# Will this change to a Trainium2 kernel pass its check?

The kernel runs 3 model parts in a row (electra, cnx2, lstm) on the 8 cores of one Trainium2 chip. It is written with Tile and Bass and kept as a source tree under src/, which a build step joins into one file. The check builds it, runs it in the instruction-level simulator with the race detector on, and compares the outputs with a reference. The source before the change passes.

## The change

~~~diff
--- a/src/lstm/chunks.py
+++ b/src/lstm/chunks.py
@@ -12,7 +12,7 @@
         return self.rows == BATCH
     def tile(self, kit, name):
         return kit.tile(f"{name}{self.q}")
-CHUNKS = [Chunk(q, first, steps) for q, (first, steps) in enumerate(((0, 4), (4, 4), (8, 2), (10, 1), (11, 1)))]
-LANDING = (0, 1, 0, 2, 1)
+CHUNKS = [Chunk(q, first, steps) for q, (first, steps) in enumerate(((0, 4), (4, 4), (8, 3), (11, 1)))]
+LANDING = (0, 1, 0, 2)
 PIECES = sorted({c.piece for c in CHUNKS})
 
--- a/src/lstm/leave.py
+++ b/src/lstm/leave.py
@@ -7,9 +7,11 @@
 def total(kit, psum, ex, c):
     nc, parts, y2 = kit.nc, c.parts(kit), c.tile(kit, "y2_")
     ps = psum.tile([P, 512], F32, name="y2_ps", tag="one")
+    out = ps[0 : c.rows, 0:CELLS]
+    nc.tensor.matmul(out, lhsT=kit.tile(f"pick{c.piece}")[:], rhs=kit.norm8[:, 2, :], start=True, stop=False)
     for r in range(8):
-        nc.tensor.matmul(ps[0 : c.rows, 0:CELLS], lhsT=tables.columns_of(kit, c.piece, r), rhs=parts[:, r * CELLS : (r + 1) * CELLS], start=r == 0, stop=r == 7)
-    nc.vector.tensor_tensor(y2[:], ps[0 : c.rows, 0:CELLS], c.tile(kit, "base")[:], ALU.add)
+        nc.tensor.matmul(out, lhsT=tables.columns_of(kit, c.piece, r), rhs=parts[:, r * CELLS : (r + 1) * CELLS], start=False, stop=r == 7)
+    nc.vector.tensor_tensor(y2[:], out, c.tile(kit, "o_in")[:], ALU.add)
     ex.gather((landing(kit, c), y2[:], "R (g i) c -> S (R i) (g c)", dict(i=c.piece)))
 def store(kit, c):
     kit.store(kit.outs[2][c.start : c.start + c.rows, :], landing(kit, c))
--- a/src/lstm/mlp.py
+++ b/src/lstm/mlp.py
@@ -9,18 +9,16 @@
         for k in range(K):
             nc.tensor.matmul(out, lhsT=kit.w_mup[:, k, m * P : (m + 1) * P], rhs=h[:, :, k, :], start=k == 0, stop=k == K - 1)
         nc.scalar.activation(hid[:, m, :], ps[:, 0 : c.rows], ACT.Relu, bias=kit.l_col("b_mup", m), scale=1.0)
-def down(kit, psum, ex, c):
-    (narrow if c.narrow else wide)(kit, psum, ex, c)
-def wide(kit, psum, ex, c):
+def down(kit, psum, ex, c, n):
     nc, hid, part = kit.nc, c.tile(kit, "m_hid"), c.tile(kit, "part_out")
-    for n in range(DIM // WIDTH):
-        ps = psum.tile([P, 512], F32, name="mdown_ps", tag="one")
-        for k in range(KH):
-            nc.tensor.matmul(ps[0 : c.rows, :], lhsT=hid[:, k, :], rhs=kit.w_mdown[:, k, n * WIDTH : (n + 1) * WIDTH], start=k == 0, stop=k == KH - 1)
-        copy = nc.vector.tensor_copy if n % 2 else nc.scalar.copy
-        copy(part[0 : c.rows, n * WIDTH : (n + 1) * WIDTH], ps[0 : c.rows, :])
-    ex.scatter((c.parts(kit), part[0 : c.rows, :], "R (S i) c -> S (R i) c", dict(i=c.piece)))
-def narrow(kit, psum, ex, c):
+    ps = psum.tile([P, 512], F32, name="mdown_ps", tag="one")
+    for k in range(KH):
+        nc.tensor.matmul(ps[0 : c.rows, :], lhsT=hid[:, k, :], rhs=kit.w_mdown[:, k, n * WIDTH : (n + 1) * WIDTH], start=k == 0, stop=k == KH - 1)
+    copy = nc.vector.tensor_copy if n % 2 else nc.scalar.copy
+    copy(part[0 : c.rows, n * WIDTH : (n + 1) * WIDTH], ps[0 : c.rows, :])
+    if n == THIRDS - 1:
+        ex.scatter((c.parts(kit), part[0 : c.rows, :], "R (S i) c -> S (R i) c", dict(i=c.piece)))
+def down_at_once(kit, psum, ex, c):
     nc, hid, part = kit.nc, c.tile(kit, "m_hid"), c.tile(kit, "part_out")
     rows, half = slice(0, THIRDS * BATCH), WIDTH // 2
     for i in range(2):
--- a/src/lstm/norm.py
+++ b/src/lstm/norm.py
@@ -16,7 +16,6 @@
     mid, h = tile("n_mid", CELLS), c.tile(kit, "normed")[:]
     nc.vector.scalar_tensor_tensor(mid, v[:], both[:, 0:1], vectors[:, 0, :], ALU.subtract, ALU.mult)
     nc.vector.scalar_tensor_tensor(h, mid, var, vectors[:, 1, :], ALU.mult, ALU.add)
-    nc.vector.tensor_tensor(c.tile(kit, "base")[:], v[:], vectors[:, 2, :], ALU.add)
 def turned(kit, psum, ex, c):
     nc, n, h, out = kit.nc, c.rows, c.tile(kit, "normed"), c.tile(kit, "hT_out")
     ident = kit.ident[0:n, 0:n]
--- a/src/lstm/pipeline.py
+++ b/src/lstm/pipeline.py
@@ -5,12 +5,12 @@
 GAPS = {
     0: [("fill", 1, 0), ("load", 0)], 1: [("fill", 1, 1), ("load", 1)], 2: [("fill", 2, 0), ("load", 2)], 3: [("fill", 2, 1), ("load", 3)],
     4: [("project", 0), ("load", 4)], 5: [("fill", 3, 0), ("norm", 0), ("load", 5)], 6: [("turn", 0), ("fill", 3, 1), ("load", 6)],
-    7: [("up", 0), ("old", 1, 0)], 8: [("project", 1), ("old", 1, 1)], 9: [("down", 0), ("norm", 1), ("old", 0, 0)],
-    10: [("turn", 1), ("project", 2), ("total", 0), ("old", 0, 1)], 11: [("up", 1), ("project", 3), ("norm", 2)],
+    7: [("up", 0), ("old", 1, 0)], 8: [("project", 1), ("down", 0, 0), ("old", 1, 1)], 9: [("down", 0, 1), ("norm", 1), ("old", 0, 0)],
+    10: [("turn", 1), ("down", 0, 2), ("old", 0, 1)], 11: [("project", 2), ("up", 1)],
 }
 TAIL = [
-    ("turn", 2), ("down", 1), ("norm", 3), ("project", 4), ("store", 0), ("turn", 3), ("up", 2), ("total", 1), ("norm", 4), ("down", 2), ("up", 3),
-    ("down", 3), ("store", 1), ("turn", 4), ("total", 2), ("total", 3), ("store", 2), ("up", 4), ("down", 4), ("total", 4), ("store", 3), ("store", 4),
+    ("norm", 2), ("project", 3), ("down", 1, 0), ("turn", 2), ("down", 1, 1), ("norm", 3), ("down", 1, 2), ("turn", 3), ("up", 2), ("total", 0), ("store", 0),
+    ("down", 2, 0), ("down", 2, 1), ("down", 2, 2), ("up", 3), ("down", 3), ("total", 1), ("store", 1), ("total", 2), ("total", 3), ("store", 2), ("store", 3),
 ]
 class Pipeline:
     def __init__(self, kit, work, psum, ex, stream):
@@ -36,8 +36,8 @@
         norm.turned(self.kit, self.psum, self.ex, CHUNKS[q])
     def up(self, q):
         mlp.up(self.kit, self.psum, CHUNKS[q])
-    def down(self, q):
-        mlp.down(self.kit, self.psum, self.ex, CHUNKS[q])
+    def down(self, q, *third):
+        (mlp.down if third else mlp.down_at_once)(self.kit, self.psum, self.ex, CHUNKS[q], *third)
     def total(self, q):
         leave.total(self.kit, self.psum, self.ex, CHUNKS[q])
     def store(self, q):
--- a/src/lstm/plan.py
+++ b/src/lstm/plan.py
@@ -18,12 +18,12 @@
         Buffer("l_b_o", [1, CELLS], BF, "start", "tail"),
         Buffer("w_mup", [P, K, HID], BF, "enter", "tail"),
         Buffer("w_mdown", [P, KH, DIM], BF, "enter", "tail"),
-        Buffer("norm8", [8, 3, CELLS], BF, "start", "conv1"),
+        Buffer("norm8", [8, 3, CELLS], BF, "start", "tail"),
     ]
     for n in PIECES:
         out += [
-            Buffer(f"pick{n}", [8, 8 * n], BF, "conv1", "conv1"),
-            Buffer(f"vectors{n}", [8 * n, 3, CELLS], BF, "conv1", "tail"),
+            Buffer(f"pick{n}", [8, 8 * n], BF, "conv1", "tail"),
+            Buffer(f"vectors{n}", [8 * n, 2, CELLS], BF, "conv1", "tail"),
             Buffer(f"spread{n}", [8 * n, 15 * n], BF, "conv1", "tail"),
             Buffer(f"mean{n}", [8 * n, 8 * n], F32, "conv1", "tail"),
         ]
@@ -35,7 +35,6 @@
             Buffer(f"o_out{q}", [P, CELLS], F32, "steps", "tail"),
             Buffer(f"normed{q}", [c.rows, CELLS], BF, "steps", "tail"),
             Buffer(f"o_in{q}", [c.rows, CELLS], F32, "start", "tail"),
-            Buffer(f"base{q}", [c.rows, CELLS], F32, "steps", "tail"),
             Buffer(f"y2_{q}", [c.rows, CELLS], BF, "steps", "tail"),
             Buffer(f"hT_out{q}", [P, K, c.piece], BF, "steps", "tail"),
             Buffer(f"hT_in{q}", [P, 8, K, c.piece], BF, "start", "tail"),
--- a/src/lstm/project.py
+++ b/src/lstm/project.py
@@ -1,32 +1,20 @@
-from src.common.kit import ALU, F32, P
+from src.common.kit import F32, P
 from src.lstm.config import BATCH, CELLS, K, THIRDS, state_column
 def run(kit, psum, ex, c):
-    (narrow if c.narrow else wide)(kit, psum, ex, c)
-def state(kit, step, k):
-    col = state_column(k)
-    return kit.trail[:, step, col : col + BATCH]
-def wide(kit, psum, ex, c):
-    out = c.tile(kit, "o_out")[0 : c.rows, :]
+    nc, out, x = kit.nc, c.tile(kit, "o_out"), c.tile(kit, "x_cols")
     ps = psum.tile([P, 512], F32, name="proj_ps", tag="one")
-    rows = [ps[st * BATCH : (st + 1) * BATCH, 0:CELLS] for st in range(c.steps)]
-    for st in range(c.steps):
-        kit.nc.tensor.matmul(rows[st], lhsT=kit.ones_row[:, 0:BATCH], rhs=kit.l_b_o[:], start=True, stop=False)
+    width = CELLS // THIRDS if c.narrow else CELLS
+    tiles = [(c.first, slice(j * width, (j + 1) * width)) for j in range(THIRDS)] if c.narrow else [(c.first + st, slice(0, CELLS)) for st in range(c.steps)]
+    band = lambda i: slice(i * BATCH, (i + 1) * BATCH)
+    for i, (step, cols) in enumerate(tiles):
+        nc.tensor.matmul(ps[band(i), 0:width], lhsT=kit.ones_row[:, 0:BATCH], rhs=kit.l_b_o[:, cols], start=True, stop=False)
+        nc.tensor.matmul(ps[band(i), 0:width], lhsT=kit.ident[band(i), band(i)], rhs=x[band(i), 0:width], start=False, stop=False)
     for k in range(K):
-        for st in range(c.steps):
-            kit.nc.tensor.matmul(rows[st], lhsT=state(kit, c.first + st, k), rhs=kit.l_w_o[:, k, :], start=False, stop=k == K - 1)
-    kit.nc.vector.tensor_tensor(out, ps[0 : c.rows, 0:CELLS], c.tile(kit, "x_cols")[0 : c.rows, :], ALU.add)
-    ex.scatter((c.tile(kit, "o_in")[:], out, "R (S i) c -> S (R i) c", dict(i=c.piece)))
-def narrow(kit, psum, ex, c):
-    n = CELLS // THIRDS
-    part, cols = slice(0, THIRDS * BATCH), [slice(j * n, (j + 1) * n) for j in range(THIRDS)]
-    out, x = c.tile(kit, "o_out")[part, 0:n], c.tile(kit, "x_cols")[part, 0:n]
-    ps = psum.tile([P, 512], F32, name="proj_ps", tag="one")
-    rows = [ps[j * BATCH : (j + 1) * BATCH, 0:n] for j in range(THIRDS)]
-    for j in range(THIRDS):
-        kit.nc.tensor.matmul(rows[j], lhsT=kit.ones_row[:, 0:BATCH], rhs=kit.l_b_o[:, cols[j]], start=True, stop=False)
-    for k in range(K):
-        for j in range(THIRDS):
-            kit.nc.tensor.matmul(rows[j], lhsT=state(kit, c.first, k), rhs=kit.l_w_o[:, k, cols[j]], start=False, stop=k == K - 1)
-    kit.nc.vector.tensor_tensor(out, ps[part, 0:n], x, ALU.add)
-    ex.scatter((c.tile(kit, "o_in")[:], out, "R (n S i) c -> S (R i) (n c)", dict(n=THIRDS, i=c.piece)))
+        for i, (step, cols) in enumerate(tiles):
+            at = state_column(k)
+            nc.tensor.matmul(ps[band(i), 0:width], lhsT=kit.trail[:, step, at : at + BATCH], rhs=kit.l_w_o[:, k, cols], start=False, stop=k == K - 1)
+    all_rows = slice(0, len(tiles) * BATCH)
+    nc.scalar.copy(out[all_rows, 0:width], ps[all_rows, 0:width])
+    form, sizes = ("R (n S i) c -> S (R i) (n c)", dict(n=THIRDS, i=c.piece)) if c.narrow else ("R (S i) c -> S (R i) c", dict(i=c.piece))
+    ex.scatter((c.tile(kit, "o_in")[:], out[all_rows, 0:width], form, sizes))
 
--- a/src/lstm/tables.py
+++ b/src/lstm/tables.py
@@ -16,12 +16,10 @@
     nc.tensor.transpose(ps[0:8, 0:m], core[0:m, :], ident)
     nc.vector.tensor_copy(kit.tile(f"pick{n}")[:], ps[0:8, 0:m])
 def vectors(kit, psum, n):
-    m, wide = 8 * n, 2 * CELLS
-    for lo in (0, wide):
-        cols = min(3 * CELLS, lo + wide) - lo
-        ps = psum.tile([P, 512], F32, name="norm8_ps", tag="one")
-        kit.nc.tensor.matmul(ps[0:m, 0:cols], lhsT=kit.tile(f"pick{n}")[:], rhs=kit.norm8[:].rearrange("r v c -> r (v c)")[:, lo : lo + cols], start=True, stop=True)
-        kit.nc.scalar.copy(kit.tile(f"vectors{n}")[:].rearrange("p v c -> p (v c)")[:, lo : lo + cols], ps[0:m, 0:cols])
+    m, cols = 8 * n, 2 * CELLS
+    ps = psum.tile([P, 512], F32, name="norm8_ps", tag="one")
+    kit.nc.tensor.matmul(ps[0:m, 0:cols], lhsT=kit.tile(f"pick{n}")[:], rhs=kit.norm8[:, 0:2, :].rearrange("r v c -> r (v c)"), start=True, stop=True)
+    kit.nc.scalar.copy(kit.tile(f"vectors{n}")[:].rearrange("p v c -> p (v c)"), ps[0:m, 0:cols])
 def columns_of(kit, n, r):
     return kit.tile(f"spread{n}")[:, 7 * n - n * r : 15 * n - n * r]
 
--- a/src/schedule.py
+++ b/src/schedule.py
@@ -59,6 +59,7 @@
     ffn.up(kit, psum)
     taps.build(kit, 0, range(3, 6))
     ffn.down(kit, work, psum)
+    stream.run(cnx2_load.rest(kit))
     electra_out.send(kit, ex)
 def second_layer(kit, ex, work, psum, stream):
     nc = kit.nc
@@ -82,7 +83,7 @@
         warm.spin(kit, psum, 6)
         up.run(kit, work, psum, b)
         stream.hold(kit.tile(f"hid{b}")[0:1, 0, 0:16])
-        stream.run(lstm_load.drive(kit, 3) + lstm_load.projection(kit) if b else lstm_load.drive(kit, 0, 1))
+        stream.run(lstm_load.drive(kit, 2, 3) if b else lstm_load.drive(kit, 0, 1))
         down.partial(kit, work, psum, ex, b)
         if b == 0:
             taps.build(kit, 1, range(3, 5))
@@ -100,7 +101,7 @@
                 cnx2_out.turned(kit, ex, half)
         if b == 0:
             stream.hold(kit.u1[0:1, 5, 0:16])
-            stream.run(cnx2_load.rest(kit) + lstm_load.drive(kit, 2))
+            stream.run(lstm_load.projection(kit))
     cnx2_out.rows(kit, psum, ex)
 def third_layer(kit, ex, work, psum, stream):
     psum.use(gates_a=[0, 1], gates_b=[2, 3], one=[4, 5, 6])
~~~

## Review

The diff alters chunks, projection, norm tables, pipeline order and the stream order of weight loads. In which order are the loads, holds and zones run?

~~~text
$ cat -n src/schedule.py | sed -n '1,80p'
1	from concourse import bass, mybir
2	from src.common import consts, warm, zone
3	from src.common.arena import Arena
4	from src.common.exchange import Exchange
5	from src.common.kit import BF, Kit
6	from src.common.psum import Banks
7	from src.common.stream import Stream
8	from src.electra import attention, ffn, load as electra_load, mix, out as electra_out, plan as electra_plan, qkv
9	from src.cnx2 import down, enter, load as cnx2_load, out as cnx2_out, plan as cnx2_plan, taps, up
10	from src.cnx2.config import BLOCKS, HALO, HALVES, KD, MAIN, WINDOW
11	from src.cnx2.conv import Conv, send
12	from src.lstm import load as lstm_load, plan as lstm_plan, start, tables
13	from src.electra.config import HEAD, OWN
14	from src.lstm import gates
15	from src.lstm.chunks import CHUNKS, LANDING, PIECES
16	from src.lstm.config import DIM, KIN, TRAIL
17	from src.lstm.pipeline import Pipeline
18	ENGINES = {getattr(mybir.EngineType, x) for x in ("PE", "Activation", "DVE", "Pool", "SP")}
19	def run(tc, ins, outs):
20	    kit = Kit(tc, ins, outs)
21	    ex = Exchange(kit, 48)
22	    with tc.tile_pool(name="arena", bufs=1) as pool, tc.tile_pool(name="work", bufs=2) as work, tc.tile_pool(name="banks", bufs=1, space=bass.MemoryType.PSUM) as banks:
23	        kit.sb = Arena(pool, consts.buffers() + electra_plan.buffers() + cnx2_plan.buffers() + lstm_plan.buffers())
24	        psum = Banks(banks)
25	        zone.lay_out(kit, heads=HEAD, own=OWN, blocks=KD * MAIN, width=KD * WINDOW, trail=TRAIL)
26	        ex.landing("zone", "size_in0", "size_in1", "y1T_in")
27	        ex.landing(*[f"part_in{i}" for i in set(LANDING)], *[f"{name}{c.q}" for c in CHUNKS for name in ("o_in", "hT_in")])
28	        ex.landing_in_dram("y0_d", [640, 512], BF)
29	        ex.landing_in_dram("y1_d", [384, 768], BF)
30	        for c in CHUNKS[:-1]:
31	            ex.landing_in_dram(f"y2_d{c.q}", [c.rows, DIM], BF)
32	        with ex.open(), tc.manual_schedule(engines=ENGINES):
33	            stream = Stream(kit)
34	            first_layer(kit, ex, work, psum, stream)
35	            second_layer(kit, ex, work, psum, stream)
36	            third_layer(kit, ex, work, psum, stream)
37	def first_layer(kit, ex, work, psum, stream):
38	    stream.run(electra_load.first(kit))
39	    consts.build(kit)
40	    psum.use(one=[0, 1, 2, 3, 4, 5, 6])
41	    warm.spin(kit, psum, 8)
42	    columns = [electra_load.vectors(kit), cnx2_load.vectors(kit), lstm_load.vectors(kit)]
43	    stream.run(columns[0].loads("act"))
44	    everyones, own = lstm_load.small(kit)
45	    stream.run(columns[1].loads("pool") + columns[2].loads("pool"))
46	    stream.run(electra_load.own_rows(kit) + electra_load.rest(kit) + cnx2_load.gains(kit) + everyones + lstm_load.back(kit, 0, 1))
47	    qkv.run(kit, psum)
48	    psum.use(two=[0, 2], mix=[4], low=[6], high=[7])
49	    attention.run(kit, work, psum)
50	    psum.use(one=[0, 1, 2, 3, 4, 5, 6])
51	    mix.send(kit, ex)
52	    stream.hold(kit.mix_in[0:1, 0, 0:16])
53	    stream.run(electra_load.last(kit) + cnx2_load.first(kit) + own + lstm_load.back(kit, 2, 3))
54	    for c in columns[1:]:
55	        c.turn(psum)
56	    taps.build(kit, 0, range(3))
57	    warm.spin(kit, psum, 6)
58	    mix.run(kit, work, psum)
59	    ffn.up(kit, psum)
60	    taps.build(kit, 0, range(3, 6))
61	    ffn.down(kit, work, psum)
62	    electra_out.send(kit, ex)
63	def second_layer(kit, ex, work, psum, stream):
64	    nc = kit.nc
65	    psum.use(one=[0, 1, 2], sum=[3, 6], two=[4], small=[6])
66	    enter.run(kit, psum)
67	    conv = Conv(kit, psum, 0)
68	    for half in HALVES:
69	        conv.run(half)
70	    for b in range(BLOCKS):
71	        send(kit, work, psum, ex, b, conv)
72	        if b == 0:
73	            enter.residual(kit, 0, kit.taken0, 0, WINDOW, masked=True)
74	            taps.build(kit, 1, range(2))
75	            taps.build(kit, 1, range(2, 3), nc.scalar)
76	        else:
77	            down.keep_full(kit, 0, totals)
78	            enter.residual(kit, 1, [kit.x1_full[:, a, :] for a in range(KD)], HALO, MAIN)
79	            for n in PIECES:
80	                tables.build(kit, work, psum, n)
~~~

Lines 22 to 62 of src/schedule.py showed the arena, the landings and the first layer's order of loads and holds, and named Arena at line 23 as the object that places the buffers. How does Arena place tiles and which lifetimes does it accept?

~~~text
$ cat -n src/common/arena.py | sed -n '1,45p'
1	from concourse import mybir
2	STAGES = (
3	    "start", "qkv", "attend", "mix", "ffn", "enter", "conv0", "up0", "down0", "conv1", "up1", "down1", "leave", "drive", "steps", "tail",
4	)
5	ALIGN = 32
6	CAPACITY = 176 * 1024
7	class Buffer:
8	    def __init__(self, name, shape, dtype, born, dies):
9	        self.name, self.shape, self.dtype = name, list(shape), dtype
10	        self.born, self.dies = STAGES.index(born), STAGES.index(dies)
11	        size = mybir.dt.size(dtype)
12	        for d in shape[1:]:
13	            size *= d
14	        self.size, self.offset = -(-size // ALIGN) * ALIGN, None
15	def place(buffers):
16	    placed = []
17	    for b in buffers:
18	        at = 0
19	        for other in sorted(placed, key=lambda o: o.offset):
20	            together = other.born <= b.dies and b.born <= other.dies
21	            if together and at < other.offset + other.size and other.offset < at + b.size:
22	                at = other.offset + other.size
23	        b.offset = at
24	        placed.append(b)
25	    return max(b.offset + b.size for b in buffers)
26	def assign(buffers):
27	    life = lambda b: b.dies - b.born
28	    orders = (lambda b: -b.size, lambda b: -life(b) * b.size, lambda b: (-life(b), -b.size), lambda b: (b.born, -b.size), lambda b: (-b.dies, -b.size))
29	    keys = [lambda b, key=key: (life(b) < len(STAGES) - 1, key(b)) for key in orders]
30	    best = min(keys, key=lambda key: place(sorted(buffers, key=key)))
31	    top = place(sorted(buffers, key=best))
32	    need = max(sum(b.size for b in buffers if b.born <= s <= b.dies) for s in range(len(STAGES)))
33	    assert top <= CAPACITY, f"the arena needs {top} bytes a partition, {need} at the fullest stage"
34	    return top
35	class Arena:
36	    def __init__(self, pool, plans):
37	        self.pool, self.tiles = pool, {}
38	        self.plan = {b.name: b for b in plans}
39	        assert len(self.plan) == len(plans), "a name is planned twice"
40	        self.top = assign(plans)
41	    def __getitem__(self, name):
42	        if name not in self.tiles:
43	            b = self.plan[name]
44	            self.tiles[name] = self.pool.tile(b.shape, b.dtype, name=name, offset=b.offset)
45	        return self.tiles[name]
~~~

Lines 15 to 25 of src/common/arena.py showed that two buffers may share bytes when their stages do not overlap. Which tiles does rest in src/cnx2/load.py, one of the moved loads, write?

~~~text
$ cat -n src/cnx2/load.py | sed -n '1,25p'
1	import numpy as np
2	from src.common.columns import Columns
3	from src.common.kit import P, rows
4	from src.cnx2.config import BLOCKS, HALO, MAIN, WINDOW
5	def vectors(kit):
6	    ins, cols = kit.ins, Columns(kit, "c")
7	    for b in range(BLOCKS):
8	        for name in ("b_up", "grn", "b_down", "ls"):
9	            cols.add(f"{name}{b}", ins[f"cnx2_{name}{b}"])
10	        cols.add(f"taps{b}", ins[f"cnx2_taps{b}"].rearrange("j (a w) -> (j a) w", w=P))
11	    return cols
12	def whole(kit, name, src):
13	    return ("sp", kit.tile(name), [(kit.tile(name)[:], src)])
14	def weight(kit, name, b):
15	    return whole(kit, f"c_{name}{b}", kit.ins[f"cnx2_{name}{b}"].rearrange("(k p) n -> p k n", p=P))
16	def first(kit):
17	    edge = np.ones((8, WINDOW), np.float32)
18	    edge[0, :HALO] = 0.0
19	    edge[7, WINDOW - HALO :] = 0.0
20	    out = [whole(kit, "edge", kit.nc.inline_tensor(edge, name="edge_table")[rows(kit.pid, 1), :].to_broadcast([P, WINDOW])), weight(kit, "w_up", 0), weight(kit, "w_down", 0)]
21	    return out
22	def gains(kit):
23	    return [whole(kit, f"c_{name}{b}", kit.ins[f"cnx2_{name}{b}"].partition_broadcast(MAIN)) for b in range(BLOCKS) for name in ("g_a", "b_a")]
24	def rest(kit):
25	    return [weight(kit, "w_up", 1), weight(kit, "w_down", 1)]
~~~

At which stages are the buffers of src/cnx2/plan.py, among them the tiles written by rest, born and at which do they die, so that loads during ffn can be compared?

~~~text
$ cat -n src/cnx2/plan.py | sed -n '1,35p'
1	from src.common.arena import Buffer
2	from src.common.kit import BF, F32, P
3	from src.cnx2.config import BLOCKS, DIM, HID, KD, KH, MAIN, ROWS, TAPS, WIDTHS, WINDOW
4	def buffers():
5	    out = [
6	        Buffer("c_rows", [P, P], BF, "start", "mix"),
7	        Buffer("c_cols", [P, P], F32, "start", "leave"),
8	        Buffer("edge", [P, WINDOW], F32, "start", "conv0"),
9	        Buffer("u0", [P, 4, WINDOW], BF, "enter", "conv0"),
10	        Buffer("x1_full", [P, KD, WINDOW], F32, "down0", "conv1"),
11	        Buffer("y1", [MAIN, DIM], BF, "leave", "tail"),
12	        Buffer("y1T_in", [P, 8, KD, MAIN], BF, "start", "tail"),
13	        Buffer("plain", [P, KD, ROWS], F32, "up0", "down1"),
14	    ]
15	    for b in range(BLOCKS):
16	        w = WIDTHS[b]
17	        last = "leave" if b else "down1"
18	        out += [
19	            Buffer(f"c_g_a{b}", [MAIN, DIM], BF, "start", f"conv{b}"),
20	            Buffer(f"c_b_a{b}", [MAIN, DIM], BF, "start", f"conv{b}"),
21	            Buffer(f"c_w_up{b}", [P, KD, HID], BF, "enter" if b else "start", f"up{b}"),
22	            Buffer(f"c_w_down{b}", [P, KH, DIM], BF, "enter" if b else "start", f"down{b}"),
23	            Buffer(f"diag{b}", [P, KD, TAPS, P], BF, "conv0" if b else "start", f"conv{b}"),
24	            Buffer(f"bl{b}", [P, KD], F32, "enter", f"down{b}"),
25	            Buffer(f"xb{b}", [P, KD, w], F32, "enter" if b == 0 else "conv1", f"down{b}"),
26	            Buffer(f"h_out{b}", [P, KD, MAIN], BF, f"conv{b}", f"up{b}"),
27	            Buffer(f"hid{b}", [P, KH, ROWS], BF, f"up{b}", f"down{b}"),
28	            Buffer(f"scaled{b}", [P, KH, ROWS], BF, f"up{b}", f"down{b}"),
29	            Buffer(f"squares{b}", [P, KH], F32, f"up{b}", f"up{b}"),
30	            Buffer(f"size_out{b}", [1, 1], F32, f"up{b}", f"down{b}"),
31	            Buffer(f"size_in{b}", [1, 8, 1], F32, "start", "tail"),
32	            Buffer(f"y_out{b}", [P, 8, KD, w], BF, f"down{b}", last),
33	            Buffer(f"u{b + 1}", [P, KD, w], BF, f"down{b}", last),
34	        ]
35	    return out
~~~

The diff shows only parts of src/lstm/plan.py. What are the born and dies stages of its buffers?

~~~text
$ cat -n src/lstm/plan.py | sed -n '1,45p'
1	from src.common.arena import Buffer
2	from src.common.kit import BF, F32, P
3	from src.lstm.chunks import CHUNKS, LANDING, PIECES
4	from src.lstm.config import BATCH, CELLS, DIM, GATES, HID, K, KH, STEPS, TRAIL, WIDE
5	def buffers():
6	    out = [
7	        Buffer("l_rows", [P, P], BF, "start", "mix"),
8	        Buffer("l_cols", [P, P], F32, "start", "tail"),
9	        Buffer("w_back", [P, K, GATES], BF, "start", "steps"),
10	        Buffer("w_in", [P, K, GATES], BF, "start", "steps"),
11	        Buffer("b_in", [1, GATES], BF, "start", "steps"),
12	        Buffer("h0", [BATCH, DIM], BF, "start", "drive"),
13	        Buffer("c0", [BATCH, CELLS], BF, "start", "drive"),
14	        Buffer("h0T", [P, K, BATCH], BF, "start", "steps"),
15	        Buffer("cell", [P, WIDE], F32, "start", "steps"),
16	        Buffer("zone", [P, STEPS * TRAIL], BF, "start", "tail"),
17	        Buffer("l_w_o", [P, K, CELLS], BF, "enter", "tail"),
18	        Buffer("l_b_o", [1, CELLS], BF, "start", "tail"),
19	        Buffer("w_mup", [P, K, HID], BF, "enter", "tail"),
20	        Buffer("w_mdown", [P, KH, DIM], BF, "enter", "tail"),
21	        Buffer("norm8", [8, 3, CELLS], BF, "start", "conv1"),
22	    ]
23	    for n in PIECES:
24	        out += [
25	            Buffer(f"pick{n}", [8, 8 * n], BF, "conv1", "conv1"),
26	            Buffer(f"vectors{n}", [8 * n, 3, CELLS], BF, "conv1", "tail"),
27	            Buffer(f"spread{n}", [8 * n, 15 * n], BF, "conv1", "tail"),
28	            Buffer(f"mean{n}", [8 * n, 8 * n], F32, "conv1", "tail"),
29	        ]
30	    out += [Buffer(f"part_in{i}", [P, DIM], BF, "start", "tail") for i in set(LANDING)]
31	    for c in CHUNKS:
32	        q = c.q
33	        out += [
34	            Buffer(f"x_cols{q}", [P, CELLS], BF, "drive", "tail"),
35	            Buffer(f"o_out{q}", [P, CELLS], F32, "steps", "tail"),
36	            Buffer(f"normed{q}", [c.rows, CELLS], BF, "steps", "tail"),
37	            Buffer(f"o_in{q}", [c.rows, CELLS], F32, "start", "tail"),
38	            Buffer(f"base{q}", [c.rows, CELLS], F32, "steps", "tail"),
39	            Buffer(f"y2_{q}", [c.rows, CELLS], BF, "steps", "tail"),
40	            Buffer(f"hT_out{q}", [P, K, c.piece], BF, "steps", "tail"),
41	            Buffer(f"hT_in{q}", [P, 8, K, c.piece], BF, "start", "tail"),
42	            Buffer(f"m_hid{q}", [P, KH, c.rows], BF, "steps", "tail"),
43	            Buffer(f"part_out{q}", [P, DIM], BF, "steps", "tail"),
44	        ]
45	    return out
~~~

src/cnx2/plan.py showed c_w_up1 and c_w_down1 born at enter. Hazards: bytes of ffn tiles, part_in0 shared by chunks 0 and 2, engine order. How does Exchange order a remote write after the receiver's reads?

~~~text
$ cat -n src/common/exchange.py | sed -n '1,25p'
1	from contextlib import contextmanager
2	from src.common.kit import CORES
3	GROUP = [list(range(CORES))]
4	class Exchange:
5	    def __init__(self, kit, sems):
6	        self.kit, self.count, self.landings, self.cc = kit, sems, [], None
7	    def landing(self, *names):
8	        self.landings += [self.kit.sb[name] for name in names]
9	    def landing_in_dram(self, name, shape, dtype):
10	        self.kit.t[name] = self.kit.nc.dram_tensor(name, shape, dtype)[:, :]
11	        self.landings.append(self.kit.t[name])
12	    @contextmanager
13	    def open(self):
14	        with self.kit.tc.collective(replica_groups=GROUP, shared_outs=[x[:] for x in self.landings], sems=self.count) as cc:
15	            self.cc, self.free = cc, list(cc.sems)
16	            yield
17	    def _send(self, parts, form):
18	        sem, total = self.free.pop(0), 0
19	        for out, src, pattern, *sizes in parts:
20	            total += self.cc.remote_dma_broadcast_einops(out, src, remote_sem=sem, sizes=sizes[0] if sizes else None, **{form: pattern})
21	        self.cc.wait_inc(sem, total, acquire=[part[0] for part in parts])
22	    def gather(self, *parts):
23	        self._send(parts, "repeat")
24	    def scatter(self, *parts):
25	        self._send(parts, "rearrange")
~~~

src/common/exchange.py showed one fresh semaphore per send with no acknowledgement. What is the present order of the gaps, the tail and the step loop in src/lstm/pipeline.py?

~~~text
$ cat -n src/lstm/pipeline.py | sed -n '1,56p'
1	from src.common import warm
2	from src.lstm import gates, leave, load, mlp, norm, project, step
3	from src.lstm.chunks import CHUNKS
4	from src.lstm.config import FILL, STEPS
5	GAPS = {
6	    0: [("fill", 1, 0), ("load", 0)], 1: [("fill", 1, 1), ("load", 1)], 2: [("fill", 2, 0), ("load", 2)], 3: [("fill", 2, 1), ("load", 3)],
7	    4: [("project", 0), ("load", 4)], 5: [("fill", 3, 0), ("norm", 0), ("load", 5)], 6: [("turn", 0), ("fill", 3, 1), ("load", 6)],
8	    7: [("up", 0), ("old", 1, 0)], 8: [("project", 1), ("old", 1, 1)], 9: [("down", 0), ("norm", 1), ("old", 0, 0)],
9	    10: [("turn", 1), ("project", 2), ("total", 0), ("old", 0, 1)], 11: [("up", 1), ("project", 3), ("norm", 2)],
10	}
11	TAIL = [
12	    ("turn", 2), ("down", 1), ("norm", 3), ("project", 4), ("store", 0), ("turn", 3), ("up", 2), ("total", 1), ("norm", 4), ("down", 2), ("up", 3),
13	    ("down", 3), ("store", 1), ("turn", 4), ("total", 2), ("total", 3), ("store", 2), ("up", 4), ("down", 4), ("total", 4), ("store", 3), ("store", 4),
14	]
15	class Pipeline:
16	    def __init__(self, kit, work, psum, ex, stream):
17	        self.kit, self.work, self.psum, self.ex, self.stream = kit, work, psum, ex, stream
18	        self.gates, self.done = {}, 0
19	    def fill(self, q, g):
20	        if q not in self.gates:
21	            self.gates[q] = gates.open_fill(self.psum)
22	        gates.fill(self.kit, self.gates[q], q, g)
23	    def old(self, i, half):
24	        out, src = self.kit.outs[i], (self.kit.y0_d, self.kit.y1_d)[i]
25	        rows = out.shape[0] // 2
26	        self.stream.hold(self.kit.trail[0:1, self.done - 1, 32:48])
27	        self.kit.store(out[half * rows : (half + 1) * rows, :], src[half * rows : (half + 1) * rows, :])
28	    def load(self, i):
29	        self.stream.hold(self.kit.trail[0:1, self.done - 1, 32:48])
30	        self.stream.run([load.feed_forward(self.kit)[i]])
31	    def project(self, q):
32	        project.run(self.kit, self.psum, self.ex, CHUNKS[q])
33	    def norm(self, q):
34	        norm.run(self.kit, self.work, self.psum, CHUNKS[q])
35	    def turn(self, q):
36	        norm.turned(self.kit, self.psum, self.ex, CHUNKS[q])
37	    def up(self, q):
38	        mlp.up(self.kit, self.psum, CHUNKS[q])
39	    def down(self, q):
40	        mlp.down(self.kit, self.psum, self.ex, CHUNKS[q])
41	    def total(self, q):
42	        leave.total(self.kit, self.psum, self.ex, CHUNKS[q])
43	    def store(self, q):
44	        leave.store(self.kit, CHUNKS[q])
45	    def run(self):
46	        warm.spin(self.kit, self.psum, 10)
47	        for g in range(2):
48	            self.fill(0, g)
49	        for i in range(STEPS):
50	            step.run(self.kit, self.work, self.ex, self.gates[i // FILL], i)
51	            self.done = i + 1
52	            self.emit(GAPS[i])
53	        self.emit(TAIL)
54	    def emit(self, items):
55	        for name, *args in items:
56	            getattr(self, name)(*args)
~~~

src/lstm/pipeline.py line 9 ran total 0 before turn 2, while the diff puts total 0 after turn 2 and turn 3. The diff of src/lstm/leave.py shows a new opening matmul and a read of o_in. How is landing chosen and what does store read?

~~~text
$ cat -n src/lstm/leave.py | sed -n '1,15p'
1	from src.common.kit import ALU, F32, P
2	from src.lstm import tables
3	from src.lstm.chunks import CHUNKS
4	from src.lstm.config import CELLS, DIM
5	def landing(kit, c):
6	    return kit.y1T_in[0 : c.rows].rearrange("p r a t -> p (r a t)")[:, 0:DIM] if c is CHUNKS[-1] else c.tile(kit, "y2_d")
7	def total(kit, psum, ex, c):
8	    nc, parts, y2 = kit.nc, c.parts(kit), c.tile(kit, "y2_")
9	    ps = psum.tile([P, 512], F32, name="y2_ps", tag="one")
10	    for r in range(8):
11	        nc.tensor.matmul(ps[0 : c.rows, 0:CELLS], lhsT=tables.columns_of(kit, c.piece, r), rhs=parts[:, r * CELLS : (r + 1) * CELLS], start=r == 0, stop=r == 7)
12	    nc.vector.tensor_tensor(y2[:], ps[0 : c.rows, 0:CELLS], c.tile(kit, "base")[:], ALU.add)
13	    ex.gather((landing(kit, c), y2[:], "R (g i) c -> S (R i) (g c)", dict(i=c.piece)))
14	def store(kit, c):
15	    kit.store(kit.outs[2][c.start : c.start + c.rows, :], landing(kit, c))
~~~

The diff changes CHUNKS and LANDING in src/lstm/chunks.py. How are rows, start, piece, parts and narrow computed for a chunk of three steps?

~~~text
$ cat -n src/lstm/chunks.py | sed -n '1,17p'
1	from src.lstm.config import BATCH
2	class Chunk:
3	    def __init__(self, q, first, steps):
4	        self.q, self.first, self.steps = q, first, steps
5	        self.rows = steps * BATCH
6	        self.piece = self.rows // 8
7	        self.start = first * BATCH
8	    def parts(self, kit):
9	        return kit.tile(f"part_in{LANDING[self.q]}")[0 : self.rows, :]
10	    @property
11	    def narrow(self):
12	        return self.rows == BATCH
13	    def tile(self, kit, name):
14	        return kit.tile(f"{name}{self.q}")
15	CHUNKS = [Chunk(q, first, steps) for q, (first, steps) in enumerate(((0, 4), (4, 4), (8, 2), (10, 1), (11, 1)))]
16	LANDING = (0, 1, 0, 2, 1)
17	PIECES = sorted({c.piece for c in CHUNKS})
~~~

The diff removes base from src/lstm/norm.py and has total read o_in instead. What is v there and on which engines do norm and turned run?

~~~text
$ cat -n src/lstm/norm.py | sed -n '1,31p'
1	from src.common.kit import ALU, BF, F32, P
2	from src.lstm.config import CELLS, EPS, GROUP
3	def run(kit, work, psum, c):
4	    nc, v, vectors, n = kit.nc, c.tile(kit, "o_in"), kit.tile(f"vectors{c.piece}"), c.rows
5	    tile = lambda name, m: work.tile([P, m], F32, name=name)[0:n, :]
6	    six, mv, both, var = tile("n_stats", 6), tile("n_mv", 2), tile("n_both", 2), tile("n_var", 1)
7	    nc.vector.bn_stats(six, v[:])
8	    nc.vector.bn_aggr(mv, six)
9	    nc.vector.scalar_tensor_tensor(mv[:, 1:2], mv[:, 0:1], mv[:, 0:1], mv[:, 1:2], ALU.mult, ALU.add)
10	    ps = psum.tile([P, 512], F32, name="n_ps", tag="one")
11	    nc.tensor.matmul(ps[0:n, 0:2], lhsT=kit.tile(f"mean{c.piece}")[:], rhs=mv, start=True, stop=True)
12	    nc.vector.tensor_copy(both, ps[0:n, 0:2])
13	    nc.vector.scalar_tensor_tensor(var, both[:, 0:1], both[:, 0:1], both[:, 1:2], ALU.mult, ALU.subtract)
14	    nc.vector.tensor_scalar(var, var, -1.0, EPS, ALU.mult, ALU.add)
15	    nc.gpsimd.tensor_tensor(var, var, kit.minus_half[0:n, :], ALU.pow)
16	    mid, h = tile("n_mid", CELLS), c.tile(kit, "normed")[:]
17	    nc.vector.scalar_tensor_tensor(mid, v[:], both[:, 0:1], vectors[:, 0, :], ALU.subtract, ALU.mult)
18	    nc.vector.scalar_tensor_tensor(h, mid, var, vectors[:, 1, :], ALU.mult, ALU.add)
19	    nc.vector.tensor_tensor(c.tile(kit, "base")[:], v[:], vectors[:, 2, :], ALU.add)
20	def turned(kit, psum, ex, c):
21	    nc, n, h, out = kit.nc, c.rows, c.tile(kit, "normed"), c.tile(kit, "hT_out")
22	    ident = kit.ident[0:n, 0:n]
23	    ps = psum.tile([P, 1024], BF, name="turn_ps", tag="one")
24	    nc.tensor.transpose(ps[:, 0:n], h[:, 0:P], ident)
25	    for half in range(2):
26	        nc.tensor.transpose(ps[half * GROUP : (half + 1) * GROUP, P : P + n], h[:, P:CELLS], ident)
27	    nc.vector.tensor_copy(out[:, 0:8, :].rearrange("p r i -> p (r i)"), ps[:, 0:n])
28	    for half in range(2):
29	        part = slice(half * GROUP, (half + 1) * GROUP)
30	        nc.vector.tensor_copy(out[part, 8:12, :], ps[part, P : P + n].rearrange("p (j h i) -> p j h i", h=2, i=c.piece)[:, :, half, :])
31	    ex.gather((c.tile(kit, "hT_in")[:], out[:], "R p k i -> S p R k i"))
~~~

The moved load of c_w_up1 and c_w_down1 writes buffers born at enter and stands after ffn.down and before electra_out.send. Which buffers of src/electra/plan.py die at ffn, the stage before enter, and so may share bytes with c_w_up1 and c_w_down1?

~~~text
$ cat -n src/electra/plan.py | sed -n '1,32p'
1	from src.common.arena import Buffer
2	from src.common.kit import BF, F32, P
3	from src.electra.config import DIM, HEAD, HID, KD, KH, OWN, ROWS, SPREAD, TILES
4	def buffers():
5	    return [Buffer(f"x_sb{i}", [P, DIM], BF, "start", "qkv") for i in range(TILES)] + [
6	        Buffer("w_qk", [P, KD, 2 * HEAD], BF, "start", "qkv"),
7	        Buffer("w_v", [P, KD, HEAD], BF, "start", "qkv"),
8	        Buffer("b_v", [1, HEAD], BF, "start", "qkv"),
9	        Buffer("e_rows", [P, P], BF, "start", "qkv"),
10	        Buffer("e_cols", [P, P], F32, "start", "ffn"),
11	        Buffer("x_own", [OWN, DIM], BF, "start", "mix"),
12	        Buffer("e_w_o", [HEAD, 8, DIM], BF, "start", "mix"),
13	        Buffer("e_b_o", [1, DIM], BF, "start", "mix"),
14	        Buffer("e_b_down", [1, DIM], BF, "start", "ffn"),
15	        Buffer("e_g_a", [SPREAD, DIM], BF, "start", "mix"),
16	        Buffer("e_b_a", [SPREAD, DIM], BF, "start", "mix"),
17	        Buffer("e_g_m", [SPREAD, DIM], BF, "start", "ffn"),
18	        Buffer("e_b_m", [SPREAD, DIM], BF, "start", "ffn"),
19	        Buffer("e_w_up", [P, KD, HID], BF, "start", "ffn"),
20	        Buffer("e_w_down", [P, KH, DIM], BF, "start", "ffn"),
21	        Buffer("xT", [P, KD, ROWS], BF, "qkv", "qkv"),
22	        Buffer("b_q_scaled", [P, 1], F32, "qkv", "qkv"),
23	        Buffer("qT", [HEAD, ROWS], BF, "qkv", "attend"),
24	        Buffer("kT", [HEAD, ROWS], BF, "qkv", "attend"),
25	        Buffer("v", [P, TILES, HEAD], BF, "qkv", "attend"),
26	        Buffer("pT", [P, TILES, ROWS], BF, "attend", "attend"),
27	        Buffer("mix_out", [HEAD, 8, OWN], BF, "attend", "mix"),
28	        Buffer("x1", [OWN, DIM], BF, "mix", "ffn"),
29	        Buffer("x1T", [P, KD, OWN], BF, "ffn", "ffn"),
30	        Buffer("e_hid", [P, KH, OWN], BF, "ffn", "ffn"),
31	        Buffer("y0", [OWN, DIM], BF, "ffn", "tail"),
32	    ]
~~~

src/electra/plan.py lines 10, 14, 17 to 20 and 28 to 30 have the tiles that die at ffn, dead before the moved load, and y0 (line 31) lives to tail. What does mlp.up read from hT_in and what does down at once (the old narrow) do, so that the order between a peer's turn and a core's down 2 can be followed?

~~~text
$ cat -n src/lstm/mlp.py | sed -n '1,34p'
1	from src.common.kit import ACT, F32, P
2	from src.lstm.config import BATCH, DIM, K, KH, THIRDS
3	WIDTH = 512
4	def up(kit, psum, c):
5	    nc, h, hid = kit.nc, c.tile(kit, "hT_in"), c.tile(kit, "m_hid")
6	    for m in range(KH):
7	        ps = psum.tile([P, 512], F32, name="mup_ps", tag="one")
8	        out = ps[:, 0 : c.rows].rearrange("p (s i) -> p s i", i=c.piece)
9	        for k in range(K):
10	            nc.tensor.matmul(out, lhsT=kit.w_mup[:, k, m * P : (m + 1) * P], rhs=h[:, :, k, :], start=k == 0, stop=k == K - 1)
11	        nc.scalar.activation(hid[:, m, :], ps[:, 0 : c.rows], ACT.Relu, bias=kit.l_col("b_mup", m), scale=1.0)
12	def down(kit, psum, ex, c):
13	    (narrow if c.narrow else wide)(kit, psum, ex, c)
14	def wide(kit, psum, ex, c):
15	    nc, hid, part = kit.nc, c.tile(kit, "m_hid"), c.tile(kit, "part_out")
16	    for n in range(DIM // WIDTH):
17	        ps = psum.tile([P, 512], F32, name="mdown_ps", tag="one")
18	        for k in range(KH):
19	            nc.tensor.matmul(ps[0 : c.rows, :], lhsT=hid[:, k, :], rhs=kit.w_mdown[:, k, n * WIDTH : (n + 1) * WIDTH], start=k == 0, stop=k == KH - 1)
20	        copy = nc.vector.tensor_copy if n % 2 else nc.scalar.copy
21	        copy(part[0 : c.rows, n * WIDTH : (n + 1) * WIDTH], ps[0 : c.rows, :])
22	    ex.scatter((c.parts(kit), part[0 : c.rows, :], "R (S i) c -> S (R i) c", dict(i=c.piece)))
23	def narrow(kit, psum, ex, c):
24	    nc, hid, part = kit.nc, c.tile(kit, "m_hid"), c.tile(kit, "part_out")
25	    rows, half = slice(0, THIRDS * BATCH), WIDTH // 2
26	    for i in range(2):
27	        ps = psum.tile([P, 512], F32, name="mdown_ps", tag="one")
28	        for k in range(KH):
29	            for n in range(THIRDS):
30	                lo = n * WIDTH + i * half
31	                nc.tensor.matmul(ps[n * BATCH : (n + 1) * BATCH, 0:half], lhsT=hid[:, k, :], rhs=kit.w_mdown[:, k, lo : lo + half], start=k == 0, stop=k == KH - 1)
32	        copy = nc.scalar.copy if i else nc.vector.tensor_copy
33	        copy(part[rows, i * half : (i + 1) * half], ps[rows, 0:half])
34	    ex.scatter((c.parts(kit), part[rows, 0:WIDTH], "R (n S i) c -> S (R i) (n c)", dict(n=THIRDS, i=c.piece)))
~~~

Does the changed kernel race on part_in0, where chunk 2 may be written before a peer's total 0 has read chunk 0?

## Verdict

1. The change merges chunks into four, moves loads, adds matmuls for bias and residual, and puts total 0 after turn 3 and up 2 in TAIL.
2. LANDING (chunks.py 16 and the diff) gives chunks 0 and 2 the same part_in0. exchange.py 17 to 21 sends without asking receivers; wait_inc there names the send's own semaphore and its landings, and nothing in these lines reports a receiver's reads.
3. Before: pipeline.py lines 9 and 12 put total 0 ahead of turn 2. Both use PE (leave.py 11, norm.py 24 to 26), so a peer's hT_in2 arrival implied its total 0 reads were over. mlp.up reads hT_in2 (mlp.py 10) before down 2 scatters.
4. Now turn 2 precedes total 0. A core can gather all hT_in2, run up 2, its own total 0 and down 2, and scatter into a peer's part_in0 while that peer has not read chunk 0. Its own total 0 does not need the peers' total 0; store 0 awaits y2_d0 but holds back no scatter in the lines read. This race weighs most and should fire.
5. Moved loads: the tiles that die at ffn die before them (electra/plan.py 10, 14, 17 to 20 and 28 to 30) and y0 lives to tail. Buffers may share bytes only when their stages do not overlap (arena.py 15 to 25); norm8 and pick, which died at conv1 (lstm/plan.py 21 and 25), are extended to tail.
6. Open: the arena's new top, which weighs less.

Forecast: data race.

## The check

~~~text
tile_stack_electra_cnx2_lstm.py: 45 modules, 1204 lines
E   concourse.bass_interp.WorkerRaceCondition: Worker process crashed during simulation: 1 (exit code 1), 2 (exit code 1), 3 (exit code 1), 4 (exit code 1), 5 (exit code 1), 6 (exit code 1), 7 (exit code 1), 8 (exit code 1)
E   Worker 1 raised bass_rust.PsumBankConflict: PSUM bank conflict (core 0): PE WRITE(proj_ps_2112) and the earlier PE WRITE(proj_ps_2112) both use PSUM bank 4, partitions 32-63, and nothing orders them: the earlier instruction is PE instruction #2060 and engine PE is only synchronized with PE instructions through #1868. PSUM collision: two Tensor Engine matmuls from different row tiles (stationary operands at SBUF partitions 0 and 32, tiling mode 32x32) write the same PSUM bank quadrant (partitions 32-63 and 32-63) without ordering. The PE array runs different row tiles of one tiling mode concurrently; on trn2 this is NRT error 1004 (PSUM_COLLISION) at 4 or more fp32 columns per matmul and silently wrong sums at 1-2 columns. Order the two with a semaphore wait, or put them on different banks. (neuron-cc's scheduler fences such pairs, in a pass concourse does not run; Tile serializes the accesses to each PSUM bank.)
E   Prior Instruction I-2115 :  PE Matmult out=[dt.float32@proj_ps_2112_set+16384:[[512, 32], [1, 192]]] in=[dt.bfloat16@l_b_o_211_set:[[192, 1], [1, 192]], dt.bfloat16@ones_row_171_set:[[512, 1], [1, 32]]] start_tensor_calc=True stop_tensor_calc=False tile_size=(32, 32) tile_position=(0, 32) ldweights=False  layer=timed_kernel
E   Current Instruction I-2116 :  PE Matmult out=[dt.float32@proj_ps_2112_set+16384:[[512, 32], [1, 192]]] in=[dt.bfloat16@x_cols0_1484_set+6144:[[192, 32], [1, 192]], dt.bfloat16@ident_164_set+4128:[[128, 32], [1, 32]]] start_tensor_calc=False stop_tensor_calc=False tile_size=(32, 32) tile_position=(32, 32) ldweights=False  layer=timed_kernel
E   Prior WRITE AP: PhysicalAccessPattern(ap=[[512, 32], [1, 192]], offset=16384, dtype=dt.float32, dynamic_ap_info=None, memref='proj_ps_2112', memsetref='proj_ps_2112_set', shape_register=None, bass_ap=None)
E   Current WRITE AP: PhysicalAccessPattern(ap=[[512, 32], [1, 192]], offset=16384, dtype=dt.float32, dynamic_ap_info=None, memref='proj_ps_2112', memsetref='proj_ps_2112_set', shape_register=None, bass_ap=None)
E   Prior Instruction Traceback:
E     File "test_sim_stack_electra_cnx2_lstm.py", line 1161, in test_tile_stack_electra_cnx2_lstm
E       _rtest()
E     File "test_sim_stack_electra_cnx2_lstm.py", line 867, in test_tile_stack_electra_cnx2_lstm
E       _ret = tile_stack_electra_cnx2_lstm_kernel(tc, ins, outs)
E     File "src/main.py:6, in tile_stack_electra_cnx2_lstm_kernel
E       schedule__run(tc, ins, outs)
E     File "src/schedule.py:36, in schedule__run
E       schedule__third_layer(kit, ex, work, psum, stream)
E     File "src/schedule.py:110, in schedule__third_layer
E       lstm_pipeline__Pipeline(kit, work, psum, ex, stream).run()
E     File "src/lstm/pipeline.py:52, in run
E       self.emit(lstm_pipeline__GAPS[i])
E     File "src/lstm/pipeline.py:56, in emit
E       getattr(self, name)(*args)
E     File "src/lstm/pipeline.py:32, in project
E       lstm_project__run(self.kit, self.psum, self.ex, lstm_chunks__CHUNKS[q])
E     File "src/lstm/project.py:10, in lstm_project__run
E       nc.tensor.matmul(ps[band(i), 0:width], lhsT=kit.ones_row[:, 0:lstm_config__BATCH], rhs=kit.l_b_o[:, cols], start=True, stop=False)
E   Current Instruction Traceback:
E     File "test_sim_stack_electra_cnx2_lstm.py", line 1161, in test_tile_stack_electra_cnx2_lstm
E       _rtest()
E     File "test_sim_stack_electra_cnx2_lstm.py", line 867, in test_tile_stack_electra_cnx2_lstm
E       _ret = tile_stack_electra_cnx2_lstm_kernel(tc, ins, outs)
E     File "src/main.py:6, in tile_stack_electra_cnx2_lstm_kernel
E       schedule__run(tc, ins, outs)
E     File "src/schedule.py:36, in schedule__run
E       schedule__third_layer(kit, ex, work, psum, stream)
E     File "src/schedule.py:110, in schedule__third_layer
E       lstm_pipeline__Pipeline(kit, work, psum, ex, stream).run()
E     File "src/lstm/pipeline.py:52, in run
E       self.emit(lstm_pipeline__GAPS[i])
E     File "src/lstm/pipeline.py:56, in emit
E       getattr(self, name)(*args)
...
E       lstm_project__run(self.kit, self.psum, self.ex, lstm_chunks__CHUNKS[q])
E     File "src/lstm/project.py:11, in lstm_project__run
E       nc.tensor.matmul(ps[band(i), 0:width], lhsT=kit.ident[band(i), band(i)], rhs=x[band(i), 0:width], start=False, stop=False)
E   (The other workers' errors are in this exception's `raised`, and on stderr.)
1 failed
~~~

## Finding the cause

The run answered with a PsumBankConflict, not the part_in0 race: project.py lines 10 and 11 wrote partitions 32 to 63 of bank 4 from row tiles 0 and 32. What does the row tile follow from, and when do writes of two row tiles collide, by 01-tensor-engine.md?

~~~text
$ cat -n docs/trainium-docs/engines/01-tensor-engine.md | sed -n '385,440p'
(library or docs, not printed)
~~~

On which lines of the changed src/lstm/project.py are the row slices of ident and x taken and where is all_rows defined?

~~~text
$ cat -n src/lstm/project.py | sed -n '1,20p'
1	from src.common.kit import F32, P
2	from src.lstm.config import BATCH, CELLS, K, THIRDS, state_column
3	def run(kit, psum, ex, c):
4	    nc, out, x = kit.nc, c.tile(kit, "o_out"), c.tile(kit, "x_cols")
5	    ps = psum.tile([P, 512], F32, name="proj_ps", tag="one")
6	    width = CELLS // THIRDS if c.narrow else CELLS
7	    tiles = [(c.first, slice(j * width, (j + 1) * width)) for j in range(THIRDS)] if c.narrow else [(c.first + st, slice(0, CELLS)) for st in range(c.steps)]
8	    band = lambda i: slice(i * BATCH, (i + 1) * BATCH)
9	    for i, (step, cols) in enumerate(tiles):
10	        nc.tensor.matmul(ps[band(i), 0:width], lhsT=kit.ones_row[:, 0:BATCH], rhs=kit.l_b_o[:, cols], start=True, stop=False)
11	        nc.tensor.matmul(ps[band(i), 0:width], lhsT=kit.ident[band(i), band(i)], rhs=x[band(i), 0:width], start=False, stop=False)
12	    for k in range(K):
13	        for i, (step, cols) in enumerate(tiles):
14	            at = state_column(k)
15	            nc.tensor.matmul(ps[band(i), 0:width], lhsT=kit.trail[:, step, at : at + BATCH], rhs=kit.l_w_o[:, k, cols], start=False, stop=k == K - 1)
16	    all_rows = slice(0, len(tiles) * BATCH)
17	    nc.scalar.copy(out[all_rows, 0:width], ps[all_rows, 0:width])
18	    form, sizes = ("R (n S i) c -> S (R i) (n c)", dict(n=THIRDS, i=c.piece)) if c.narrow else ("R (S i) c -> S (R i) c", dict(i=c.piece))
19	    ex.scatter((c.tile(kit, "o_in")[:], out[all_rows, 0:width], form, sizes))
~~~

Lines 431 to 433 of 01-tensor-engine.md gave the answer: the row tile follows from the operand's start partition, and unordered writes of two row tiles to one quadrant of a bank collide. Does a residual matmul whose operands start at partition 0 clear the bank conflict?

The message names two PE writes to proj_ps, bank 4, partitions 32 to 63, from row tiles 0 and 32 in the 32x32 mode, with nothing to order them. src/lstm/project.py line 10 writes band 1 with ones_row, which starts at SBUF partition 0, position (0, 32). The new line 11 then writes the same band with ident[band(i), band(i)] and x[band(i)], which start at partition 32, position (32, 32). The PE array may run both row tiles at once, so the sums collide. Before the change the residual was added on the vector engine, and both kinds of matmul into the bank read operands from partition 0. Line 11 set the conflict off.

~~~diff
--- a/src/lstm/project.py
+++ b/src/lstm/project.py
@@ -8,7 +8,7 @@
     band = lambda i: slice(i * BATCH, (i + 1) * BATCH)
     for i, (step, cols) in enumerate(tiles):
         nc.tensor.matmul(ps[band(i), 0:width], lhsT=kit.ones_row[:, 0:BATCH], rhs=kit.l_b_o[:, cols], start=True, stop=False)
-        nc.tensor.matmul(ps[band(i), 0:width], lhsT=kit.ident[band(i), band(i)], rhs=x[band(i), 0:width], start=False, stop=False)
+        nc.tensor.matmul(ps[band(i), 0:width], lhsT=kit.ident[0 : len(tiles) * BATCH, band(i)], rhs=x[0 : len(tiles) * BATCH, 0:width], start=False, stop=False)
     for k in range(K):
         for i, (step, cols) in enumerate(tiles):
             at = state_column(k)
~~~

The bank conflict in proj_ps should be gone, with band i picked by the columns of ident. The run will likely still fail, with a data race on part_in0: the scatter of down 2 against a peer's reads in total 0.

~~~text
tile_stack_electra_cnx2_lstm.py: 45 modules, 1204 lines
E   concourse.bass_interp.WorkerRaceCondition: Worker process crashed during simulation: 1 (exit code 1), 2 (exit code 1), 3 (exit code 1), 4 (exit code 1), 5 (exit code 1), 6 (exit code 1), 7 (exit code 1), 8 (exit code 1)
E   Worker 1 raised bass_rust.RaceCondition: Multi-core race on part_in0_107: prior op issued by core 1, current op issued by core 2 (detected on core 0)
E   WRITE(part_in0_107) without proper synchronization with prior op WRITE(part_in0_107) that updates collective_30_88 to 6, but this WRITE only waited on collective_30_88 >= 0.
E   Prior Instruction I-2939 :  PL RemoteDMABroadcastHostgenTriggerAnt wait:S[Activation_88]>=124 out=[dt.bfloat16@part_in0_107_set:[[1536, 128], [1, 1536]]] in=[dt.bfloat16@part_out0_2716_set:[[1536, 128], [1, 1536]]] contiguous_bytes=3072 remote_sem=131 remote_sem_name=collective_30_88 local_sem_update=SyncUpdate(sync_type='semaphore', id=190, ant_name='DMAHOSTGEN3_88', update_mode='sem-add-imm', update_value=16, update_reg=None) src_stride_d=4194304 src_stride_i=262144 src_stride_j=0 dst_stride_s=4194304 dst_stride_i=262144 dst_stride_j=0 dim_i=16 dim_j=1 dst_shared=False cce=0 cce_dtype=0 replica_group_size=8 port_peer_only=False  layer=timed_kernel
E   Current Instruction I-3314 :  PL RemoteDMABroadcastHostgenTriggerAnt wait:S[Activation_88]>=140 out=[dt.bfloat16@part_in0_107_set:[[1536, 96], [1, 1536]]] in=[dt.bfloat16@part_out2_3298_set:[[1536, 96], [1, 1536]]] contiguous_bytes=3072 remote_sem=139 remote_sem_name=collective_38_88 local_sem_update=SyncUpdate(sync_type='semaphore', id=173, ant_name='DMAHOSTGEN0_88', update_mode='sem-add-imm', update_value=16, update_reg=None) src_stride_d=3145728 src_stride_i=262144 src_stride_j=0 dst_stride_s=3145728 dst_stride_i=262144 dst_stride_j=0 dim_i=12 dim_j=1 dst_shared=False cce=0 cce_dtype=0 replica_group_size=8 port_peer_only=False  layer=timed_kernel
E   Prior WRITE AP: PhysicalAccessPattern(ap=[[1536, 16], [1, 1536]], offset=24576, dtype=dt.bfloat16, dynamic_ap_info=None, memref='part_in0_107', memsetref='part_in0_107_set', shape_register=None, bass_ap=None)
E   Current WRITE AP: PhysicalAccessPattern(ap=[[1536, 12], [1, 1536]], offset=36864, dtype=dt.bfloat16, dynamic_ap_info=None, memref='part_in0_107', memsetref='part_in0_107_set', shape_register=None, bass_ap=None)
E   Shadow view of prior WRITE:1957
E   Shadow view of current WRITE:2198
E   Prior Instruction Traceback:
E     File "test_sim_stack_electra_cnx2_lstm.py", line 1161, in test_tile_stack_electra_cnx2_lstm
E       _rtest()
E     File "test_sim_stack_electra_cnx2_lstm.py", line 867, in test_tile_stack_electra_cnx2_lstm
E       _ret = tile_stack_electra_cnx2_lstm_kernel(tc, ins, outs)
E     File "src/main.py:6, in tile_stack_electra_cnx2_lstm_kernel
E       schedule__run(tc, ins, outs)
E     File "src/schedule.py:36, in schedule__run
E       schedule__third_layer(kit, ex, work, psum, stream)
E     File "src/schedule.py:110, in schedule__third_layer
E       lstm_pipeline__Pipeline(kit, work, psum, ex, stream).run()
E     File "src/lstm/pipeline.py:52, in run
E       self.emit(lstm_pipeline__GAPS[i])
E     File "src/lstm/pipeline.py:56, in emit
E       getattr(self, name)(*args)
E     File "src/lstm/pipeline.py:40, in down
E       (lstm_mlp__down if third else lstm_mlp__down_at_once)(self.kit, self.psum, self.ex, lstm_chunks__CHUNKS[q], *third)
E     File "src/lstm/mlp.py:20, in lstm_mlp__down
E       ex.scatter((c.parts(kit), part[0 : c.rows, :], "R (S i) c -> S (R i) c", dict(i=c.piece)))
E     File "src/common/exchange.py:25, in scatter
E       self._send(parts, "rearrange")
E     File "src/common/exchange.py:20, in _send
E       total += self.cc.remote_dma_broadcast_einops(out, src, remote_sem=sem, sizes=sizes[0] if sizes else None, **{form: pattern})
E     File "concourse/tile.py", line 989, in remote_dma_broadcast_einops
E     File "concourse/bass.py", line 830, in remote_dma_broadcast_einops
E   Current Instruction Traceback:
E     File "test_sim_stack_electra_cnx2_lstm.py", line 1161, in test_tile_stack_electra_cnx2_lstm
E       _rtest()
E     File "test_sim_stack_electra_cnx2_lstm.py", line 867, in test_tile_stack_electra_cnx2_lstm
...
E       trigger = self.tc.nc.gpsimd.remote_dma_broadcast_einops(
E     File "concourse/bass.py", line 830, in remote_dma_broadcast_einops
E   (The other workers' errors are in this exception's `raised`, and on stderr.)
1 failed
~~~

The bank conflict is gone from the output, and the run answered with a RaceCondition on part_in0: the scatter of chunk 0 from core 1 against that of chunk 2 from core 2, both into core 0, with collective_30 unwaited. Does total 0 ahead of turn 2 order the second scatter?

RaceCondition names part_in0 on core 0: I-2939, core 1's scatter of part_out0, raises collective_30 to 6, while I-3314, core 2's scatter of part_out2 from src/lstm/mlp.py line 20, waited for it only to 0. LANDING (0, 1, 0, 2) gives chunks 0 and 2 that tile. Core 2 reaches down 2 after up 2, which needs core 0's hT_in2 from turn 2. Before the change total 0 stood in GAPS[10], ahead of turn 2 on PE, so that arrival carried core 0's wait for chunk 0 and its reads. The change moved total 0 in TAIL of src/lstm/pipeline.py behind turn 2, turn 3 and up 2, and the chain was cut.

~~~diff
--- a/src/lstm/pipeline.py
+++ b/src/lstm/pipeline.py
@@ -9,7 +9,7 @@
     10: [("turn", 1), ("down", 0, 2), ("old", 0, 1)], 11: [("project", 2), ("up", 1)],
 }
 TAIL = [
-    ("norm", 2), ("project", 3), ("down", 1, 0), ("turn", 2), ("down", 1, 1), ("norm", 3), ("down", 1, 2), ("turn", 3), ("up", 2), ("total", 0), ("store", 0),
+    ("norm", 2), ("project", 3), ("down", 1, 0), ("total", 0), ("turn", 2), ("down", 1, 1), ("norm", 3), ("down", 1, 2), ("turn", 3), ("up", 2), ("store", 0),
     ("down", 2, 0), ("down", 2, 1), ("down", 2, 2), ("up", 3), ("down", 3), ("total", 1), ("store", 1), ("total", 2), ("total", 3), ("store", 2), ("store", 3),
 ]
 class Pipeline:
~~~

The race on part_in0 should be gone, since each core's turn 2 follows its reads of chunk 0 on PE before peers can reach down 2. The check will likely pass, as no other shared landing among the four chunks is reused.

~~~text
tile_stack_electra_cnx2_lstm.py: 45 modules, 1204 lines
Relative error of output 0 in the simulator: 3.222e-03
Relative error of output 1 in the simulator: 4.461e-03
Relative error of output 2 in the simulator: 5.401e-03
1 passed
~~~

The fix was run again with one part left out at a time (lines of the changed kernel):
- src/lstm/pipeline.py:12: needed; without it: E   concourse.bass_interp.WorkerRaceCondition: Worker process crashed during simulation: 1 (exit code 1), 2 (exit code 1), 3 (exit code 1), 4 (exit code 1), 5 (exit code 1), 6 (exit code 1), 7 (exit c
- src/lstm/project.py:11: needed; without it: E   concourse.bass_interp.WorkerRaceCondition: Worker process crashed during simulation: 1 (exit code 1), 2 (exit code 1), 3 (exit code 1), 4 (exit code 1), 5 (exit code 1), 6 (exit code 1), 7 (exit c

## Why

In the changed project.py, line 10 wrote each band of proj_ps from ones_row at partition 0, line 11 from ident and x_cols at the band's own partitions; the first run gave PsumBankConflict on bank 4. With line 11's operands starting at partition 0, the next gave RaceCondition on part_in0, shared by chunks 0 and 2: TAIL ran total 0 after turn 2, so an arrived hT_in2 no longer implied its sender's total 0. With total 0 ahead of turn 2 the check passed; leaving out either edit failed.

The forecast missed the first fault: the verdict's six items do not weigh where line 11's operands start, partition 32 in band 1.

Before the change and in the passing version, proj_ps matmul operands started at partition 0 and total 0 preceded turn 2; versions breaking either failed.

Read before the verdict: src/schedule.py:1-80, src/common/arena.py:1-45, src/cnx2/load.py:1-25, src/cnx2/plan.py:1-35, src/lstm/plan.py:1-45, src/common/exchange.py:1-25, src/lstm/pipeline.py:1-56, src/lstm/leave.py:1-15, src/lstm/chunks.py:1-17, src/lstm/norm.py:1-31, src/electra/plan.py:1-32, src/lstm/mlp.py:1-34.
